# Will this change to a Trainium2 kernel pass its check?

The kernel runs 3 model parts in a row (dcn, ernie, nllbd) on the 8 cores of one Trainium2 chip. It is written with Tile and Bass and kept as a source tree under src/, which a build step joins into one file. The check builds it, runs it in the instruction-level simulator with the race detector on, and compares the outputs with a reference. The source before the change passes.

## The change

~~~diff
--- a/src/common/vectors.py
+++ b/src/common/vectors.py
@@ -1,23 +1,45 @@
 from concourse import mybir
 from src.common.stream import fetch
+STEP = 32
 class Vectors:
     def __init__(self, k, name, items, engine):
-        self.k, self.at, n = k, {}, 0
+        self.k, self.at, self.groups, moves = k, {}, [], []
         self.raw, self.tile = k.new(name + ".raw"), k.new(name + ".cols")
-        moves = []
         for key, views, m in items:
-            self.at[key] = n
+            if not self.groups or self.groups[-1][0] != m:
+                self.groups.append([m, 0])
+            g = len(self.groups) - 1
+            self.at[key] = g, self.groups[g][1]
             for v in views:
-                moves.append((self.raw[:, n : n + m], v.rearrange("(p m) -> p m", m=m)))
-                n += m
+                row = g * STEP + self.groups[g][1]
+                moves.append((self.raw[row : row + 1, : 128 * m], v.rearrange("(o n) -> o n", o=1)))
+                self.groups[g][1] += 1
+        self.first = [0]
+        for m, rows in self.groups:
+            self.first.append(self.first[-1] + m * even(rows))
         fetch(k.tc, engine, k.tc.alloc_semaphore(name.replace(".", "_")), moves, [self.raw])
-    def cast(self):
-        self.k.nc.vector.tensor_copy(self.tile[:], self.raw[:])
+    def cast(self, bank):
+        nc, n = self.k.nc, self.first[-1]
+        pt = self.k.arena.bank(bank, (128, n), mybir.dt.bfloat16, name="turn")
+        for g, (m, rows) in enumerate(self.groups):
+            for b in range(m):
+                at, src = self.first[g] + b * even(rows), self.raw[g * STEP : g * STEP + rows, b : 128 * m : m]
+                nc.tensor.transpose(pt[:, at : at + rows], src, self.k.ident[g * STEP : g * STEP + rows, g * STEP : g * STEP + rows])
+        for g, (m, rows) in enumerate(self.groups):
+            blocks = slice(self.first[g], self.first[g + 1])
+            out, src = (t[:, blocks].rearrange("p (m r) -> p m r", m=m)[:, :, :rows] for t in (self.tile, pt))
+            nc.vector.tensor_copy(out, src)
+    def place(self, key, index):
+        g, row = self.at[key]
+        view, b = divmod(index, self.groups[g][0])
+        return self.first[g] + b * even(self.groups[g][1]) + row + view
     def col(self, key, index=0):
-        i = self.at[key] + index
+        i = self.place(key, index)
         return self.tile[:, i : i + 1]
     def add(self, key, other, n):
-        a, b = self.at[key], self.at[other]
-        t = self.tile
-        self.k.nc.vector.tensor_tensor(t[:, a : a + n], t[:, a : a + n], t[:, b : b + n], op=mybir.AluOpType.add)
+        step, t = even(self.groups[self.at[key][0]][1]), self.tile
+        a, b = (t[:, i : i + step * (n - 1) + 1 : step] for i in (self.place(key, 0), self.place(other, 0)))
+        self.k.nc.vector.tensor_tensor(a, a, b, op=mybir.AluOpType.add)
+def even(n):
+    return n + n % 2
 
--- a/src/dcn/load.py
+++ b/src/dcn/load.py
@@ -11,7 +11,8 @@
         if i in which:
             engine.dma_start(out=t[:, half, :], in_=c.rows_of(k.ins["dcn_x"], tile, span(col, c.HALF)))
 def vectors(k, engine):
-    v = {n: k.ins[f"dcn_b_{n}"] for n in ("c0", "c1", "c2", "d1", "d2", "d3", "n")} | {"g": k.ins["dcn_g_n"]}
+    v = {n: k.ins[f"dcn_b_{n}"] for n in ("c0", "c1", "c2", "d2", "d3", "n")}
+    v |= {"g": k.ins["dcn_g_n"], "d1": k.ins["dcn_b_d1"]}
     k.dcn_vec = Vectors(k, "dcn.vec", [(n, [a], a.shape[0] // 128) for n, a in v.items()], engine)
 def turn(k, h):
     tiles, out = [k[f"dcn.n{i}"] for i in range(3)], k.new(("dcn.x0o", "dcn.x0p")[h])
--- a/src/dcn/plan.py
+++ b/src/dcn/plan.py
@@ -7,8 +7,8 @@
     ("dcn.n0", (c.LEAD, 2, c.HALF), BF16, "dcn.load", "dcn.load"),
     ("dcn.n1", (c.NEXT, 2, c.HALF), BF16, "dcn.load", "dcn.load"),
     ("dcn.n2", (c.NEXT, 2, c.HALF), BF16, "dcn.load", "dcn.load"),
-    ("dcn.vec.raw", (128, 36), BF16, "dcn.load", "dcn.load"),
-    ("dcn.vec.cols", (128, 36), F32, "dcn.load", "dcn.d3"),
+    ("dcn.vec.raw", (33, 1024), BF16, "dcn.load", "dcn.load"),
+    ("dcn.vec.cols", (128, 48), F32, "dcn.load", "dcn.d3"),
     ("dcn.x0o", BLOCK, BF16, "dcn.load", "dcn.d2"),
     ("dcn.x0p", BLOCK, BF16, "dcn.load", "dcn.d2"),
     ("dcn.x1o", BLOCK, BF16, "dcn.c0", "dcn.d2"),
--- a/src/ernie/plan.py
+++ b/src/ernie/plan.py
@@ -6,7 +6,7 @@
 BOTH = (128, 2 * c.KT, c.TOK)
 QKV, ATTN = "ernie.qkv", "late.attn"
 BUFFERS = [
-    ("ernie.vec.raw", (128, 16), BF16, "dcn.load", "dcn.d3"),
+    ("ernie.vec.raw", (4, 512), BF16, "dcn.load", "dcn.d3"),
     ("ernie.vec.cols", (128, 16), F32, "dcn.load", "late.mlp"),
     ("ernie.tab.n", (c.TILE, 4, c.DIM // 2), BF16, "dcn.load", "dcn.d3"),
     ("ernie.tab.d", (c.TILE, 4, c.DIM), BF16, "dcn.load", "dcn.d3"),
--- a/src/ernie/tables.py
+++ b/src/ernie/tables.py
@@ -23,7 +23,7 @@
     k.ernie_vec = Vectors(k, "ernie.vec", items, engine)
 def build(k, bank):
     nc = k.nc
-    k.ernie_vec.cast()
+    k.ernie_vec.cast(bank)
     dup, n, tab = k.new("ernie.tab.d"), k["ernie.tab.n"], k.new("ernie.tab")
     pairs = n[:].rearrange("p a (f o) -> p (a f) o", o=1).broadcast_to([c.TILE, 4 * c.DIM // 2, 2])
     nc.vector.tensor_copy(dup[:].rearrange("p a (f o) -> p (a f) o", o=2), pairs)
--- a/src/nllbd/plan.py
+++ b/src/nllbd/plan.py
@@ -7,11 +7,11 @@
 NORMS = ("g_a", "b_a", "g_c", "b_c", "g_m", "b_m")
 OWN = ("b_q", "b_k", "b_cq", "b_ck", "b_up")
 BIAS_ROWS = ("b_v", "b_cv", "b_o", "b_co", "b_down")
-ROWS = 8 * len(NORMS) + 4 + 4
+ROWS = 8 * len(NORMS) + 4 + 8
 SMALL = {"memory": ("ck", "cv"), "small": ("q", "k", "v", "o", "cq", "co")}
 MEM, RUN = "dcn.d3", "nllbd.run"
 BUFFERS = [
-    ("nllbd.vec.raw", (128, ROWS), BF16, "dcn.load", MEM),
+    ("nllbd.vec.raw", (65, 1024), BF16, "dcn.load", MEM),
     ("nllbd.vec.cols", (128, ROWS), F32, "dcn.load", RUN),
     ("nllbd.rows", (1, len(BIAS_ROWS), 128), BF16, "dcn.load", RUN),
     ("nllbd.tq", (c.POS, 1), F32, "dcn.load", MEM),
--- a/src/nllbd/tables.py
+++ b/src/nllbd/tables.py
@@ -5,9 +5,10 @@
 from src.nllbd import config as c
 from src.nllbd import plan
 ALU = mybir.AluOpType
-def fetch(k, engine):
+def vectors(k, engine):
     items = [(n, [k.ins["nllbd_" + n]], {"b_up": 4}.get(n, 8 if n in plan.NORMS else 1)) for n in plan.NORMS + plan.OWN]
     k.nllbd_vec = Vectors(k, "nllbd.vec", items, engine)
+def fetch(k, engine):
     rows, tq = k.new("nllbd.rows"), k.new("nllbd.tq")
     moves = [(rows[:, i, :], k.ins["nllbd_" + n].rearrange("(o n) -> o n", o=1)) for i, n in enumerate(plan.BIAS_ROWS)]
     places = 2 * np.arange(c.PART)[None, :] + np.arange(2)[:, None]
--- a/src/schedule.py
+++ b/src/schedule.py
@@ -51,8 +51,7 @@
         shared = [k[n][:] for n in landing] + [k.y0[:, :], k.y1[:, :]]
         me, other = Core(nc.sync), Core(nc.scalar)
         x = load.tiles(k)
-        load.fetch(k, x, 0, me, nc.sync, (0, 2))
-        load.fetch(k, x, 0, other, nc.scalar, (1,))
+        load.fetch(k, x, 0, me, nc.sync)
         load.fetch(k, x, 1, other, nc.scalar)
         load.vectors(k, nc.scalar)
         k.pipes = Pipes(tc)
@@ -88,42 +87,42 @@
     nc = k.nc
     warm.spin(k, 7, 36)
     load.turn(k, 0)
-    k.dcn_vec.cast()
+    load.turn(k, 1)
+    k.dcn_vec.cast(6)
     k.dcn_vec.add("d3", "n", dcn_config.KT)
-    c0 = cross.Layer(k, 0, [0, 1])
-    c0.part(0)
-    load.turn(k, 1)
-    c0.part(1)
-    c0.finish()
     ernie_tables.fetch(k, other, nc.scalar)
+    cross.layer(k, 0, [0, 1])
     deep.first(k, [2, 3, 4, 5])
     cross.layer(k, 1, [0, 1])
-    deep.share(k, "d2", k["dcn.h1o"], [2, 3])
+    nllbd_tables.vectors(k, nc.scalar)
+    deep.share(k, "d2", k["dcn.h1o"], [6, 7])
     nllbd_tables.fetch(k, nc.scalar)
     ernie, nllbd = ernie_plan.loads(k.ins, me), nllbd_plan.loads(k.ins, me)
     k.stream.follow(nllbd[:2] + ernie[:3])
     k.stream.depth = SLOW
     k.stream.follow(ernie[3:] + nllbd[2:])
-    cross.layer(k, 2, [0, 1])
-    second, h2 = deep.Own(k, "d2", k["dcn.h1o"], [4, 5], 2), k.new("dcn.h2o")
+    c2 = cross.Layer(k, 2, [0, 1])
+    c2.part(0)
+    second, h2 = deep.Own(k, "d2", k["dcn.h1o"], [2, 3], 2), k.new("dcn.h2o")
     second.product(0)
+    second.product(1)
+    c2.part(1)
+    c2.finish()
+    for bank in range(2):
+        second.close(bank)
+        deep.relu(k, second.acc, bank, "d2", h2)
     norm.center(k, 6)
-    second.product(1)
-    second.close(0)
-    deep.relu(k, second.acc, 0, "d2", h2)
-    second.close(1)
-    deep.relu(k, second.acc, 1, "d2", h2)
+    deep.share(k, "d3", h2, [4, 5])
     norm.variance(k, 7)
-    deep.share(k, "d3", h2, [2, 3])
-    third = deep.Own(k, "d3", h2, [0, 1, 4, 5], 1)
+    third = deep.Own(k, "d3", h2, [0, 1, 2, 3], 1)
     for m in range(dcn_config.KT):
         third.product(m)
-    norm.finish(k)
-    k.nllbd_vec.cast()
+    k.memory = memory.run(k, [4, 5])
+    steps(k.memory, 8)
+    k.nllbd_vec.cast(6)
     nllbd_tables.mask(k)
     ernie_tables.build(k, 6)
-    k.memory = memory.run(k, [2, 3])
-    steps(k.memory, 8)
+    norm.finish(k)
     for m in range(dcn_config.KT):
         third.close(m)
     warm.spin(k, 7, 40)
~~~

## Review

The first question is how src/schedule.py orders the loads before the change, and which engine each uses.

~~~text
$ cat -n src/schedule.py | sed -n '1,80p'
1	from contextlib import ExitStack
2	from concourse import mybir
3	from src.common import consts, norms, warm
4	from src.common.arena import Arena
5	from src.common.exchange import Exchange
6	from src.common.kernel import Kernel
7	from src.common.pipeline import Pipes
8	from src.common.spmd import Core
9	from src.common.stream import CALM, SLOT, SLOW, Stream
10	from src.dcn import config as dcn_config
11	from src.dcn import cross, deep, load, norm
12	from src.dcn import out as dcn_out
13	from src.dcn import plan as dcn_plan
14	from src.ernie import attention, mlp, oproj, qkv
15	from src.ernie import config as ernie_config
16	from src.ernie import out as ernie_out
17	from src.ernie import plan as ernie_plan
18	from src.ernie import tables as ernie_tables
19	from src.nllbd import config as nllbd_config
20	from src.nllbd import inputs, layer, memory
21	from src.nllbd import plan as nllbd_plan
22	from src.nllbd import tables as nllbd_tables
23	BF16 = mybir.dt.bfloat16
24	ET = mybir.EngineType
25	STAGES = [
26	    *("dcn.load", "dcn.c0", "dcn.d1", "dcn.c1", "dcn.d2", "dcn.d3", "ernie.qkv"),
27	    *("early.attn", "early.mlp", "nllbd.mem", "nllbd.run", "late.attn", "late.mlp"),
28	]
29	BESIDE = {
30	    "late.attn": {"early.attn", "early.mlp", "nllbd.mem", "nllbd.run"},
31	    "late.mlp": {"early.mlp", "nllbd.mem", "nllbd.run"},
32	}
33	RING = 27
34	def buffers():
35	    ring = [("ring", (128, RING * SLOT // 2), BF16, STAGES[0], STAGES[-1])]
36	    fixed = [(n, s, d, STAGES[0], STAGES[-1]) for n, s, d in consts.BUFFERS]
37	    return ring + fixed + dcn_plan.BUFFERS + ernie_plan.BUFFERS + nllbd_plan.BUFFERS
38	def shards():
39	    return dcn_config.shards() | ernie_config.shards() | nllbd_config.shards()
40	def run(tc, ins, outs):
41	    nc = tc.nc
42	    k = Kernel(tc, ins, outs)
43	    with ExitStack() as stack:
44	        k.arena = Arena(tc, STAGES, buffers(), BESIDE)
45	        k.arena.open(stack)
46	        k.y0 = nc.dram_tensor("y0_rank0", [1024, 1024], BF16)
47	        k.y1 = nc.dram_tensor("y1_rank0", [768, 1024], BF16)
48	        landing = dcn_plan.SHARED + ernie_plan.SHARED + nllbd_plan.SHARED
49	        for name in landing:
50	            k.new(name)
51	        shared = [k[n][:] for n in landing] + [k.y0[:, :], k.y1[:, :]]
52	        me, other = Core(nc.sync), Core(nc.scalar)
53	        x = load.tiles(k)
54	        load.fetch(k, x, 0, me, nc.sync, (0, 2))
55	        load.fetch(k, x, 0, other, nc.scalar, (1,))
56	        load.fetch(k, x, 1, other, nc.scalar)
57	        load.vectors(k, nc.scalar)
58	        k.pipes = Pipes(tc)
59	        k.stream = Stream(tc, k.arena.sbuf_pool, k.arena.where["ring"], RING, nc.sync)
60	        dcn = dcn_plan.loads(ins, me)
61	        k.stream.follow(dcn[:4])
62	        k.stream.depth = CALM
63	        k.stream.follow(dcn[4:])
64	        consts.build(k)
65	        k.exchange = stack.enter_context(Exchange(tc, sems=26, shared=shared))
66	        norms.load_tables(k)
67	        stages(k, me, other)
68	def stages(k, me, other):
69	    with k.tc.manual_schedule(engines={ET.PE, ET.Activation, ET.DVE, ET.Pool, ET.SP}):
70	        first_layer(k, me, other)
71	        early, late = ernie_config.EARLY, ernie_config.LATE
72	        qkv.own(k)
73	        steps(k.memory)
74	        k.stream.release("nllbd.memory")
75	        qkv.peer(k)
76	        rest = other_work(k, late)
77	        fill = lambda gap: steps(rest, FILL.get(gap, 0))
78	        front(k, early, fill)
79	        layer.run(k, [4, 5, 6, 7], fill, lambda: stored_early(k), lambda: stored_late(k, rest))
80	        k.exchange.finish()
~~~

The lines showed dcn vectors issued on nc.scalar before the manual schedule opens at line 69, and landing buffers opened first. The question now is the order of the first layer stage and the steps after it.

~~~text
$ cat -n src/schedule.py | sed -n '80,159p'
80	        k.exchange.finish()
81	FILL = {"mo": 3, "x1": 2, "pp": 3, "over": 4, "norm a": 2, "softmax 0": 2, "m0": 3, "y0": 2}
82	FILL |= {"norm c": 1, "softmax 1": 1, "m1": 3, "y1": 1, "norm m": 2, "hid": 1}
83	def steps(work, n=None):
84	    for _ in work if n is None else range(n):
85	        if n is not None:
86	            next(work, None)
87	def first_layer(k, me, other):
88	    nc = k.nc
89	    warm.spin(k, 7, 36)
90	    load.turn(k, 0)
91	    k.dcn_vec.cast()
92	    k.dcn_vec.add("d3", "n", dcn_config.KT)
93	    c0 = cross.Layer(k, 0, [0, 1])
94	    c0.part(0)
95	    load.turn(k, 1)
96	    c0.part(1)
97	    c0.finish()
98	    ernie_tables.fetch(k, other, nc.scalar)
99	    deep.first(k, [2, 3, 4, 5])
100	    cross.layer(k, 1, [0, 1])
101	    deep.share(k, "d2", k["dcn.h1o"], [2, 3])
102	    nllbd_tables.fetch(k, nc.scalar)
103	    ernie, nllbd = ernie_plan.loads(k.ins, me), nllbd_plan.loads(k.ins, me)
104	    k.stream.follow(nllbd[:2] + ernie[:3])
105	    k.stream.depth = SLOW
106	    k.stream.follow(ernie[3:] + nllbd[2:])
107	    cross.layer(k, 2, [0, 1])
108	    second, h2 = deep.Own(k, "d2", k["dcn.h1o"], [4, 5], 2), k.new("dcn.h2o")
109	    second.product(0)
110	    norm.center(k, 6)
111	    second.product(1)
112	    second.close(0)
113	    deep.relu(k, second.acc, 0, "d2", h2)
114	    second.close(1)
115	    deep.relu(k, second.acc, 1, "d2", h2)
116	    norm.variance(k, 7)
117	    deep.share(k, "d3", h2, [2, 3])
118	    third = deep.Own(k, "d3", h2, [0, 1, 4, 5], 1)
119	    for m in range(dcn_config.KT):
120	        third.product(m)
121	    norm.finish(k)
122	    k.nllbd_vec.cast()
123	    nllbd_tables.mask(k)
124	    ernie_tables.build(k, 6)
125	    k.memory = memory.run(k, [2, 3])
126	    steps(k.memory, 8)
127	    for m in range(dcn_config.KT):
128	        third.close(m)
129	    warm.spin(k, 7, 40)
130	    norm.output(k, third.acc)
131	def other_work(k, part):
132	    yield from attention.Attention(k, part, [(0, 1), (5, 6)], [2], [3]).steps()
133	    yield from oproj.run(k, part, [0, 1])
134	    yield from dcn_out.send(k, [0, 1])
135	    norms.load_tables(k)
136	    oproj.peer(k, part, 2)
137	    yield
138	    yield from mlp.up(k, part, [(2, 3), (0, 1)])
139	    yield from mlp.down(k, part, [[0, 1, 2, 3]] * 2)
140	    ernie_out.turn(k, part, [0, 1])
141	    k.done2 = ernie_out.send(k, part)
142	    k.stream.release(*("ernie." + n for n in ("o", "gate", "up", "down")))
143	    yield
144	def store(k, i, done, gathered, rows):
145	    body = lambda: k.nc.sync.dma_start(out=k.outs[i][rows, :], in_=gathered[rows, :])
146	    k.exchange.on_rank0([(*done, gathered[:, :])], [ET.SP], body)
147	def stored_early(k):
148	    store(k, 0, k.done0, k.y0, slice(0, 1024))
149	    store(k, 1, k.done1, k.y1, slice(0, 192))
150	def stored_late(k, rest):
151	    steps(rest)
152	    store(k, 1, k.done2, k.y1, slice(192, 768))
153	def front(k, part, fill):
154	    attn = attention.Attention(k, part, [(4,), (5,)], [6], [7]).steps()
155	    steps(attn, 1)
156	    attention.values(k, 0)
157	    steps(attn)
158	    fill("mo")
159	    steps(oproj.run(k, part, [4]))
~~~

The question here is how the arena in src/common/arena.py places buffers and banks.

~~~text
$ cat -n src/common/arena.py | sed -n '1,80p'
1	from concourse import bass, mybir
2	LIMIT = 207 * 1024
3	BANKS = 8
4	BANK_BYTES = 2048
5	def _size(shape, dtype):
6	    n = mybir.dt.size(dtype)
7	    for d in shape[1:]:
8	        n *= d
9	    return -(-n // 64) * 64
10	class Arena:
11	    def __init__(self, tc, stages, buffers, beside):
12	        self.tc, self.where, self.specs, self.when = tc, {}, {}, {}
13	        place = {name: i for i, name in enumerate(stages)}
14	        for name, shape, dtype, first, last in buffers:
15	            assert name not in self.specs, name
16	            self.specs[name] = (shape, dtype)
17	            used = set(stages[place[first] : place[last] + 1])
18	            self.when[name] = used, used.union(*(beside.get(s, ()) for s in used))
19	        self._place()
20	    def _meet(self, a, b):
21	        (a, near_a), (b, near_b) = self.when[a], self.when[b]
22	        return bool(a & near_b or b & near_a)
23	    def _place(self):
24	        size = {n: _size(*spec) for n, spec in self.specs.items()}
25	        for name in sorted(size, key=lambda n: (-size[n], n)):
26	            at = 0
27	            for lo, hi in sorted((self.where[o], self.where[o] + size[o]) for o in self.where if self._meet(o, name)):
28	                if at + size[name] <= lo:
29	                    break
30	                at = max(at, hi)
31	            self.where[name] = at
32	        self.top = max(self.where[n] + size[n] for n in size)
33	        assert self.top <= LIMIT, f"SBUF plan needs {self.top} bytes per partition: {sorted((-s, n) for n, s in size.items())[:50]}"
34	    def open(self, stack):
35	        self.sbuf_pool = stack.enter_context(self.tc.tile_pool(name="arena", bufs=1))
36	        self.psum_pool = stack.enter_context(self.tc.tile_pool(name="banks", bufs=1, space=bass.MemoryType.PSUM))
37	    def sb(self, name):
38	        shape, dtype = self.specs[name]
39	        return self.sbuf_pool.tile(list(shape), dtype, name=name.replace(".", "_"), offset=self.where[name])
40	    def bank(self, index, shape, dtype=mybir.dt.float32, name="acc"):
41	        assert _size(shape, dtype) <= BANK_BYTES and index < BANKS, (index, shape)
42	        return self.psum_pool.tile(list(shape), dtype, name=name, offset=index * BANK_BYTES)
~~~

Buffers are placed first fit by stage lifetime, and a bank is a pool tile at index times 2048 bytes. Two tile banks at issue are 6 and 7: src/schedule.py line 110 and 116 pass them to norm. The question now is whether norm.finish still reads a bank that the moved casts and ernie_tables.build take first.

~~~text
$ cat -n src/dcn/norm.py | sed -n '1,70p'
1	from concourse import mybir
2	from src.common import norms
3	from src.dcn import config as c
4	ALU = mybir.AluOpType
5	ACT = mybir.ActivationFunctionType
6	def center(k, bank):
7	    nc, x = k.nc, k["dcn.x3o"]
8	    own, send, cen, sq = (k.new("dcn." + n) for n in ("stat.o", "stat.s", "cen", "sq"))
9	    ps = norms.column_sums(k, bank, [x[:]], c.ROWS)
10	    nc.scalar.activation(own[:, 0, :], ps[:], ACT.Identity, scale=-1.0 / c.HALF)
11	    nc.vector.tensor_tensor(cen[:], x[:], norms.over(own[:, 0, :], c.KT), op=ALU.add)
12	    nc.vector.tensor_tensor(sq[:], cen[:], cen[:], op=ALU.mult)
13	    nc.scalar.activation(send[:, 0, :], ps[:], ACT.Identity, scale=1.0 / c.HALF)
14	def variance(k, bank):
15	    ps = norms.column_sums(k, bank, [k["dcn.sq"][:]], c.ROWS)
16	    own, send = k["dcn.stat.o"], k["dcn.stat.s"]
17	    k.nc.scalar.activation(send[:, 1, :], ps[:], ACT.Identity, scale=1.0 / c.HALF)
18	    k.exchange.swap([(k["dcn.stat.p"][:], send[:])])
19	    k.nc.scalar.activation(own[:, 1, :], ps[:], ACT.Identity, scale=1.0 / c.HALF)
20	def finish(k):
21	    nc, v = k.nc, k.dcn_vec
22	    both, ab = k.new("dcn.small"), k.new("dcn.ab")
23	    nc.vector.tensor_tensor(both[:, 0:2, :], k["dcn.stat.o"][:], k["dcn.stat.p"][:], op=ALU.add)
24	    d, var, sq = (both[:, i, :] for i in range(3))
25	    nc.vector.scalar_tensor_tensor(sq, d, 0.5, d, op0=ALU.mult, op1=ALU.mult)
26	    nc.vector.tensor_tensor(var, var, sq, op=ALU.add)
27	    norms.rstd(k, sq, var, c.EPS, scale=0.5, out=ab[:, 0, :])
28	    nc.vector.scalar_tensor_tensor(ab[:, 1, :], d, -0.5, ab[:, 0, :], op0=ALU.mult, op1=ALU.mult)
29	    t, out = k.new("dcn.t"), k.new("dcn.work")
30	    half = c.KT // 2
31	    for h in range(2):
32	        blocks = slice(h * half, (h + 1) * half)
33	        for op, i in ((ALU.mult, 0), (ALU.add, 1)):
34	            nc.vector.tensor_tensor(t[:, blocks], (t if i else k["dcn.cen"])[:, blocks], norms.over(ab[:, i, :], half), op=op)
35	        for m in range(h * half, (h + 1) * half):
36	            nc.scalar.activation(out[:, m, :], t[:, m, :], ACT.Identity, scale=v.col("g", m), bias=v.col("d3", m))
37	def output(k, acc):
38	    out, t = k.new("dcn.yo"), k["dcn.work"]
39	    for m in range(c.KT):
40	        k.nc.vector.tensor_tensor(out[:, m, :], acc(m), t[:, m, :], op=ALU.add)
41	    k.exchange.swap([(k["dcn.yp"][:, m, :], out[:, m, c.LEAD :]) for m in range(c.KT)])
~~~

Which banks does memory.run in src/nllbd/memory.py use, since it moves ahead of norm.finish?

~~~text
$ cat -n src/nllbd/memory.py | sed -n '1,70p'
1	from concourse import mybir
2	from src.nllbd import config as c
3	from src.nllbd import proj
4	BF16 = mybir.dt.bfloat16
5	def run(k, banks):
6	    nc, n, t = k.nc, k.stream.get("nllbd.mem"), k.new("nllbd.mem.t")
7	    for i in range(c.KT):
8	        pt = k.arena.bank(banks[i % 2], (128, c.MEM_TILES, 128), BF16, name="turn")
9	        for j in range(c.MEM_TILES):
10	            nc.tensor.transpose(pt[:, j, :], n[:, j, i :: c.KT], k.ident[:])
11	        (nc.scalar.copy if i % 2 else nc.vector.tensor_copy)(t[:, i, :], pt[:].rearrange("p t n -> p (t n)"))
12	        if i == c.KT - 1:
13	            k.stream.release("nllbd.mem")
14	        yield
15	    proj.heads(k, proj.small(k, "ck"), t, "b_ck", k.new("nllbd.ck")[:], banks[0])
16	    yield
17	    proj.rows(k, proj.small(k, "cv"), t, c.MEM_TILES, "b_cv", k.new("nllbd.cv")[:], banks[1])
18	    yield
~~~

Which items form ernie_vec in src/ernie/tables.py, and what does build open on its bank after the cast?

~~~text
$ cat -n src/ernie/tables.py | sed -n '1,50p'
1	import numpy as np
2	from concourse import mybir
3	from src.common.spmd import span
4	from src.common.stream import fetch as fetch_group
5	from src.common.vectors import Vectors
6	from src.ernie import config as c
7	BF16 = mybir.dt.bfloat16
8	ALU = mybir.AluOpType
9	def fetch(k, core, engine):
10	    n, tq = k.new("ernie.tab.n"), k.new("ernie.tq")
11	    moves = [
12	        (n[:, 2 * i + t, :], c.rows_of(k.ins[name], t * c.TILE, c.TILE, span(core.pair, 1)))
13	        for i, name in enumerate(("ernie_cos", "ernie_sin"))
14	        for t in range(2)
15	    ]
16	    rows = np.arange(c.HEADS * c.ROWS) % c.ROWS * c.STRIDE
17	    places = rows[None, :, None] + c.ROWS * c.STRIDE * np.arange(2) + np.arange(4)[:, None, None]
18	    table = k.nc.inline_tensor(places.astype(np.float32))
19	    moves.append((tq[:], table[span(core.pair, 1)].rearrange("o n e -> (o n) e")))
20	    fetch_group(k.tc, engine, k.tc.alloc_semaphore("ernie_tables"), moves, [n, tq])
21	    own, other = core.halves(c.HALF)
22	    items = [(n, [k.ins["ernie_" + n][span(at, c.HALF)] for at in (own, other)], c.KT) for n in ("g_a", "g_m")]
23	    k.ernie_vec = Vectors(k, "ernie.vec", items, engine)
24	def build(k, bank):
25	    nc = k.nc
26	    k.ernie_vec.cast()
27	    dup, n, tab = k.new("ernie.tab.d"), k["ernie.tab.n"], k.new("ernie.tab")
28	    pairs = n[:].rearrange("p a (f o) -> p (a f) o", o=1).broadcast_to([c.TILE, 4 * c.DIM // 2, 2])
29	    nc.vector.tensor_copy(dup[:].rearrange("p a (f o) -> p (a f) o", o=2), pairs)
30	    pt = k.arena.bank(bank, (128, 4, c.TILE), BF16, name="turn")
31	    for i in range(4):
32	        nc.tensor.transpose(pt[:, i, :], dup[:, i, :], k.ident[: c.TILE, : c.TILE])
33	    nc.scalar.copy(tab[:].rearrange("p a (t n) -> p (a t) n", t=2), pt[:])
34	    rotation(k)
35	    tk, mask, tq = k.new("ernie.tk"), k.new("ernie.mask"), k["ernie.tq"]
36	    nc.gpsimd.iota(tk[:], pattern=[[1, 4], [c.STRIDE, c.KEYS]], base=0, channel_multiplier=0, allow_small_or_imprecise_dtypes=True)
37	    for e in range(2):
38	        nc.vector.tensor_scalar(mask[:, e], tk[:], tq[:, e : e + 1], c.NEG, op0=ALU.is_gt, op1=ALU.mult)
39	def rotation(k):
40	    nc, r = k.nc, k.new("ernie.turn")
41	    view = r[:].rearrange("p (f o) -> p f o", o=2)
42	    nc.gpsimd.memset(r[:], 0.0)
43	    for at, fill, base in ((0, -1.0, -1), (1, 1.0, 0)):
44	        nc.gpsimd.affine_select(
45	            out=view[:, :, at], in_=view[:, :, at], pattern=[[-2, 64]], compare_op=ALU.not_equal, fill=fill, base=base, channel_multiplier=1
46	        )
~~~

In the printed lines norm.center and norm.variance read their sums before the moved casts and norm.finish reads no bank; norm.output reads the banks of third.acc after them. Open hazards are SBUF growth from wide raw buffers, and banks 4 and 5 kept by memory.run during qkv. Which banks do own and peer in src/ernie/qkv.py hold while the rest of k.memory runs between them on banks 4 and 5 of the change?

~~~text
$ cat -n src/ernie/qkv.py | sed -n '1,80p'
1	from concourse import mybir
2	from src.common import norms
3	from src.common.matmul import Accumulators, blocked, project
4	from src.ernie import config as c
5	F32 = mybir.dt.float32
6	ALU = mybir.AluOpType
7	KV, STAT, Q, ROT = 4, 5, (6, 7, 0, 1), (2, 3)
8	def own(k):
9	    k.new("ernie.gx"), k.new("ernie.sq")
10	    _scaled(k, 0, k["dcn.yo"][:, :, 64:])
11	    k.kv_acc = Accumulators(k, [KV], c.TOK, 2)
12	    k.q_acc = [Accumulators(k, [b], c.TOK, 2) for b in Q]
13	    _project(k, 0)
14	def _scaled(k, half, x):
15	    gx, sq = (k[n][:, half * c.KT : (half + 1) * c.KT, :] for n in ("ernie.gx", "ernie.sq"))
16	    norms.gain_and_square(k, x, gx, sq, lambda i: k.ernie_vec.col("g_a", half * c.KT + i))
17	def _project(k, half, kv=True, q=range(4)):
18	    first = half * c.KT
19	    how = dict(first=half == 0, last=half == 1)
20	    gx = k["ernie.gx"][:, first : first + c.KT]
21	    if kv:
22	        w = k.stream.get("ernie.kv")[:, half].rearrange("p m k c -> p k m c")
23	        project(k, k.kv_acc, range(2), [(w, 0, gx, c.KT)], **how)
24	    for g in q:
25	        w = blocked(k.stream.get(f"ernie.q.{half}")[:])
26	        project(k, k.q_acc[g], range(2), [(w, 0, gx, c.KT)], column=2 * g, **how)
27	def peer(k):
28	    nc = k.nc
29	    _scaled(k, 1, k["dcn.yp"][:])
30	    _project(k, 1, q=())
31	    r, tab = k.new("ernie.r"), k.new("ernie.tabr")
32	    ps = norms.column_sums(k, STAT, [k["ernie.sq"][:]], c.TOK)
33	    norms.rstd(k, r[:], ps[:], c.EPS, scale=1.0 / (2 * c.HALF))
34	    nc.vector.tensor_tensor(tab[:], k["ernie.tab"][:], norms.over(r[:], 2), op=ALU.mult)
35	    kv, copies, tmp = k.new("ernie.kv"), k.new("ernie.qs"), k.new("ernie.rope")
36	    nc.vector.tensor_tensor(kv[:, 1, :], k.kv_acc(1), r[:], op=ALU.mult)
37	    rope(k, kv[:, 0:1, :], k.kv_acc.tiles[0][:, 0:1, :], copies[:, 1, 0:1], tmp[:, 1, :, 0:1], ROT[1])
38	    k.stream.release("ernie.kv")
39	    kvall = k["ernie.kvall"]
40	    k.exchange.gather_half(lambda pair: kvall[:, pair], kv[:])
41	    q = k.new("ernie.q")
42	    for g in range(5):
43	        if g < 4:
44	            _project(k, 1, kv=False, q=(g,))
45	        if g:
46	            i, out = g - 1, q[:, :, 2 * g - 2 : 2 * g, :].rearrange("p s h n -> p h s n")
47	            rope(k, out, k.q_acc[i].tiles[0][:], copies[:, i % 2], tmp[:, i % 2], ROT[i % 2])
48	    k.stream.release("ernie.q.0", "ernie.q.1")
49	def rope(k, out, raw, copy, tmp, bank):
50	    nc, tab, n = k.nc, k["ernie.tabr"], raw.shape[1]
51	    cos, sin = (norms.over(tab[:, i, :], n) for i in range(2))
52	    nc.scalar.copy(copy, raw)
53	    rot = k.arena.bank(bank, (128, n, c.TOK), F32, name="rot")
54	    for i in range(n):
55	        nc.tensor.matmul(rot[:, i, :], lhsT=k["ernie.turn"][:], rhs=copy[:, i, :], start=i == 0, stop=i == n - 1)
56	    a, b = tmp[:, 0], tmp[:, 1]
57	    nc.vector.tensor_tensor(a, raw, cos, op=ALU.mult)
58	    nc.vector.tensor_tensor(b, rot[:], sin, op=ALU.mult)
59	    if len(out.shape) == 4:
60	        a, b = (x.rearrange("p h (s n) -> p h s n", n=c.ROWS) for x in (a, b))
61	    nc.vector.tensor_tensor(out, a, b, op=ALU.add)
~~~

How do Accumulators in src/common/matmul.py open tiles, and how does project set start and stop?

~~~text
$ cat -n src/common/matmul.py | sed -n '1,70p'
1	from concourse import mybir
2	F32 = mybir.dt.float32
3	def blocked(w):
4	    return w.rearrange("p k (m c) -> p k m c", c=128)
5	def strided(w, n):
6	    return w.rearrange("p k (c m) -> p k m c", m=n)
7	def project(k, accs, ms, parts, column=0, first=True, last=True, filled=None):
8	    nc = k.nc
9	    steps = [(w, w0 + kt, x, kt) for w, w0, x, n in parts for kt in range(n)]
10	    groups, at = [], 0
11	    for *_, n in parts:
12	        groups.append(steps[at : at + n])
13	        at += n
14	    for g, group in enumerate(groups):
15	        for m in ms:
16	            for i, (w, row, x, kt) in enumerate(group):
17	                stop = last and g == len(groups) - 1 and i == len(group) - 1 and accs.closes_bank(m)
18	                mm = nc.tensor.matmul(
19	                    accs(m),
20	                    lhsT=w[:, row, column + m],
21	                    rhs=x[:, kt],
22	                    start=first and g + i == 0 and accs.opens_bank(m),
23	                    stop=stop,
24	                )
25	                if stop and filled:
26	                    filled(mm)
27	class Accumulators:
28	    def __init__(self, k, banks, width, blocks, name="acc", used=None):
29	        per = 512 // width
30	        need = -(-blocks // per)
31	        self.blocks, self.used = blocks, used or width
32	        assert need <= len(banks), (blocks, banks)
33	        self.per, self.tiles = per, [k.arena.bank(b, (128, per, width), F32, name=name) for b in banks[:need]]
34	    def opens_bank(self, m):
35	        return m % self.per == 0
36	    def bank(self, m):
37	        return m // self.per
38	    def closes_bank(self, m):
39	        return m % self.per == self.per - 1 or m == self.blocks - 1
40	    def __call__(self, m):
41	        return self.tiles[m // self.per][:, m % self.per, : self.used]
~~~

What are the constants of src, to size the SBUF buffers?

~~~text
$ grep -rnE '^[A-Z][A-Z_, ]* = |^    \("const\.|Part\(|def (new|row_tiles|column_sums)' src
src/ernie/config.py:2:STRIDE = 4
src/ernie/config.py:3:TOK = 192
src/ernie/config.py:4:TILE = 96
src/ernie/config.py:5:HALF = 512
src/ernie/config.py:6:KT = HALF // 128
src/ernie/config.py:7:HEADS = 8
src/ernie/config.py:8:DIM = 128
src/ernie/config.py:9:ROWS = 16
src/ernie/config.py:10:UNITS = TOK // ROWS
src/ernie/config.py:11:KEYS = 32
src/ernie/config.py:12:KEY_TILES = TOK // KEYS
src/ernie/config.py:13:HIDDEN = 768
src/ernie/config.py:14:MT = HIDDEN // 128
src/ernie/config.py:15:SCALE = 0.088388348
src/ernie/config.py:16:EPS = 1e-6
src/ernie/config.py:17:NEG = -(2.0**30)
src/ernie/config.py:31:EARLY = Part("early", 0, 48, 3, (48,))
src/ernie/config.py:32:LATE = Part("late", 48, 144, 1, (72, 72))
src/ernie/tables.py:8:ALU = mybir.AluOpType
src/ernie/mlp.py:6:ALU = mybir.AluOpType
src/ernie/mlp.py:7:ACT = mybir.ActivationFunctionType
src/ernie/plan.py:6:BOTH = (128, 2 * c.KT, c.TOK)
src/ernie/plan.py:7:QKV, ATTN = "ernie.qkv", "late.attn"
src/ernie/plan.py:8:BUFFERS = [
src/ernie/plan.py:32:SHARED = ["ernie.kvall"]
src/ernie/qkv.py:6:ALU = mybir.AluOpType
src/ernie/qkv.py:7:KV, STAT, Q, ROT = 4, 5, (6, 7, 0, 1), (2, 3)
src/ernie/oproj.py:5:ALU = mybir.AluOpType
src/nllbd/proj.py:6:ACT = mybir.ActivationFunctionType
src/nllbd/proj.py:7:ALU = mybir.AluOpType
src/nllbd/config.py:1:POS = 96
src/nllbd/config.py:2:PART = POS // 2
src/nllbd/config.py:3:KT = 8
src/nllbd/config.py:4:DIM = 64
src/nllbd/config.py:5:HEADS = 2
src/nllbd/config.py:6:OWN = HEADS * DIM
src/nllbd/config.py:7:MEM = 384
src/nllbd/config.py:8:MEM_TILES = MEM // 128
src/nllbd/config.py:9:HIDDEN = 512
src/nllbd/config.py:10:SCALE = 0.125
(112 lines in all)
~~~

src/ernie/qkv.py opens kv_acc on bank 4 at line 11 and finishes it in peer at lines 30 to 37; src/schedule.py line 73 runs the rest of k.memory in between. Which bank does proj.heads open in src/nllbd/proj.py?

~~~text
$ cat -n src/nllbd/proj.py | sed -n '1,40p'
1	from concourse import mybir
2	from src.common.matmul import Accumulators, blocked, project
3	from src.nllbd import config as c
4	from src.nllbd import plan
5	F32 = mybir.dt.float32
6	ACT = mybir.ActivationFunctionType
7	ALU = mybir.AluOpType
8	def small(k, name):
9	    load = next(load for load, names in plan.SMALL.items() if name in names)
10	    return k.stream.get("nllbd." + load)[:, plan.SMALL[load].index(name)]
11	def heads(k, w, x, bias, out, bank):
12	    acc = Accumulators(k, [bank], x.shape[2], 1)
13	    project(k, acc, [0], [(blocked(w), 0, x, c.KT)])
14	    k.nc.scalar.activation(out, acc(0), ACT.Identity, bias=k.nllbd_vec.col(bias))
15	def rows(k, w, x, tiles, bias, out, bank):
16	    nc, blocks = k.nc, x.shape[1]
17	    n = x.shape[2] // tiles
18	    ps = k.arena.bank(bank, (n, tiles, c.OWN), F32, name="rows")
19	    row = k["nllbd.rows"][:, plan.BIAS_ROWS.index(bias), :]
20	    for t in range(tiles):
21	        nc.tensor.matmul(ps[:, t, :], lhsT=k.ones[0:1, :n], rhs=row, start=t == 0, stop=False)
22	        for i in range(blocks):
23	            stop = t == tiles - 1 and i == blocks - 1
24	            nc.tensor.matmul(ps[:, t, :], lhsT=x[:, i, t * n : (t + 1) * n], rhs=w[:, i, :], start=False, stop=stop)
25	    nc.scalar.copy(out, ps[:])
26	def output(k, step, w, x, bias, old, new, bank, fill):
27	    y, landed = k["nllbd.y"][:, step, :], k[f"nllbd.y{step}"]
28	    rows(k, w, x, 1, bias, y.rearrange("p (t n) -> p t n", t=1), bank)
29	    k.exchange.gather_all(landed[:], y)
30	    fill(f"y{step}")
31	    landed = landed[:].rearrange("p r n -> p (r n)")
32	    for engine, cols in ((k.nc.vector, slice(0, 640)), (k.nc.gpsimd, slice(640, 1024))):
33	        engine.tensor_tensor(new[:, cols], old[:, cols], landed[:, cols], op=ALU.add)
~~~

Which pages of docs describe tiles that overlap at a fixed offset, and a tile used after its slot was taken?

~~~text
$ grep -rnE 'offset=|overlap|released|deadlock|cycle of' docs
(library or docs, not printed)
~~~

proj.heads opens its accumulator on banks[0], now bank 4, and the grep in docs pointed to docs/trainium-docs/programming-models/02-tile.md lines 48 to 65. What does a tile on the bytes of an earlier tile wait for when that earlier tile is used again later?

~~~text
$ cat -n docs/trainium-docs/programming-models/02-tile.md | sed -n '40,75p'
(library or docs, not printed)
~~~

The Tile page states that the first write of an offset tile waits for the last use of the tiles that were written before it on its bytes. Exact SBUF placement stays uncomputed. Does the check refuse the bank 4 order between qkv.own, memory and qkv.peer?

## Verdict

1. The change turns vectors on PE, widens three raw buffers, reorders the first layer and hands memory.run banks [4, 5] instead of [2, 3].
2. Bank 4, which weighs most: nllbd KT is 8, so steps(k.memory, 8) takes the eight rounds of memory.py lines 7 to 14, each of three transposes. Its two projections run at schedule.py line 73, after qkv.own and before qkv.peer. qkv.py lines 7 and 11 open kv_acc on bank 4; own writes it with last false. Then memory.py line 15 gives heads banks[0], and proj.py line 12 opens an accumulator there. Before, that was bank 2, opened later by rope. Now the first write of heads on PE waits for the last use of kv_acc, but peer uses it at qkv.py lines 30, 36 and 37. Manual order puts those after heads. PE waits on itself: a cycle.
3. Bank 6: norm.center reads its sums before the moved nllbd and ernie casts, and norm.finish reads no bank. Closed.
4. Column layout: nllbd gives 8*6 + 4 + 4*2 = 60, ernie 4*4 = 16. Each fits cols. Closed.
5. SBUF: the exact first-fit top, and the base partition rule of transpose, were not worked out. Open, likely harmless.

Forecast: deadlock.

## The check

~~~text
tile_stack_dcn_ernie_nllbd.py: 39 modules, 1552 lines
E   concourse.bass_interp.DeadlockException: Deadlock detected!
E   Tile w_nllbd_down_2052 (needed by I-5129, InstRemoteWaitInc from src/common/stream.py:40) is waiting for a slot of tag 'offset=73728 bytes=8192 bufs=1 align_bytes=32' of pool 'arena' (bufs=1); live tiles on the bytes of that tag's free slots: w_ernie_kv_1040, w_nllbd_memory_1031.
E   Tile acc_1975 (needed by I-1976, InstMatmult from src/common/matmul.py:18) is waiting for a slot of tag 'offset=8192 bytes=2048 bufs=1 align_bytes=32' of pool 'banks' (bufs=1); all of that tag's slots are held by acc_1929.
E   If the tiles on a line above must be live at the same time, raise bufs= for their tag or give some of them another tag.
E   If tiles on the same bytes must be live at the same time, give one of them other bytes, for example with offset= or a larger ring window.
Core 0 deadlocked waiting for tile slot w_nllbd_down_2052 (space=SB, bytes=1048576, tag=Some("offset=73728 bytes=8192 bufs=1 align_bytes=32_arena_95")) in I-5129
Core 0 deadlocked waiting for tile slot acc_1975 (space=PSUM, bytes=262144, tag=Some("offset=8192 bytes=2048 bufs=1 align_bytes=32_banks_98")) in I-1976
(cores stuck: [0]; every core's waits and its program are in check.log)
1 failed
~~~

## Finding the cause

The run answered that the build refuses the order: acc_1975 at offset 8192, which is bank 4, waits for acc_1929. The fix keeps the new order and restores three bank lists. Does the kernel then build, and do the parts left open hold?

The message names acc_1975, first written by matmul I-1976 from src/common/matmul.py line 18, waiting for offset 8192, that is bank 4 (4 * 2048), held by acc_1929. src/ernie/qkv.py line 11 opens kv_acc on bank 4 in own and peer uses it at lines 30, 36 and 37. Between them src/schedule.py runs steps(k.memory), whose proj.heads opens an accumulator on banks[0]. The change made that bank 4 in memory.run(k, [4, 5]). The manual order puts heads before peer on PE, so the wait never ends; the ring tile in the message is likely stuck behind it. Banks 2 and 3 suit memory, but then third must leave them, so third returns to [0, 1, 4, 5] and the d3 share to [2, 3].

~~~diff
--- a/src/schedule.py
+++ b/src/schedule.py
@@ -112,12 +112,12 @@
         second.close(bank)
         deep.relu(k, second.acc, bank, "d2", h2)
     norm.center(k, 6)
-    deep.share(k, "d3", h2, [4, 5])
+    deep.share(k, "d3", h2, [2, 3])
     norm.variance(k, 7)
-    third = deep.Own(k, "d3", h2, [0, 1, 2, 3], 1)
+    third = deep.Own(k, "d3", h2, [0, 1, 4, 5], 1)
     for m in range(dcn_config.KT):
         third.product(m)
-    k.memory = memory.run(k, [4, 5])
+    k.memory = memory.run(k, [2, 3])
     steps(k.memory, 8)
     k.nllbd_vec.cast(6)
     nllbd_tables.mask(k)
~~~

The build likely orders all instructions, since rope opens banks 2 and 3 only after the memory projections, and the d3 share must wait for the relus that read banks 2 and 3 anyway. The check likely passes; a fault in the vector turn is the main remaining doubt.

~~~text
tile_stack_dcn_ernie_nllbd.py: 39 modules, 1552 lines
E   concourse.bass_interp.WorkerRaceCondition: Worker process crashed during simulation: 1 (exit code 1), 2 (exit code 1), 3 (exit code 1), 4 (exit code 1), 5 (exit code 1), 6 (exit code 1), 7 (exit code 1), 8 (exit code 1)
E   Worker 1 raised bass_rust.PsumBankConflict: PSUM bank conflict (core 0): PE WRITE(turn_351) and the earlier PE WRITE(turn_351) both use PSUM bank 6, partitions 0-31, and nothing orders them: the earlier instruction is PE instruction #128 and engine PE is only synchronized with PE instructions through #0. PSUM collision: two Tensor Engine matmuls from different row tiles (stationary operands at SBUF partitions 0 and 32, tiling mode 32x128) write the same PSUM bank quadrant (partitions 0-127 and 0-127) without ordering. The PE array runs different row tiles of one tiling mode concurrently; on trn2 this is NRT error 1004 (PSUM_COLLISION) at 4 or more fp32 columns per matmul and silently wrong sums at 1-2 columns. Order the two with a semaphore wait, or put them on different banks. (neuron-cc's scheduler fences such pairs, in a pass concourse does not run; Tile serializes the accesses to each PSUM bank.)
E   Prior Instruction I-355 :  PE Matmult out=[dt.bfloat16@turn_351_set+24:[[48, 128], [1, 7]]] in=[dt.bfloat16@const_ident_270_set:[[128, 7], [1, 7]], dt.bfloat16@dcn_vec_raw_133_set+3:[[1024, 7], [4, 128]]] start_tensor_calc=True stop_tensor_calc=True is_transpose=True tile_size=(32, 128) tile_position=(0, 0) ldweights=False  layer=timed_kernel
E   Current Instruction I-356 :  PE Matmult out=[dt.bfloat16@turn_351_set+32:[[48, 128], [1, 1]]] in=[dt.bfloat16@const_ident_270_set+4128:[[128, 1], [1, 1]], dt.bfloat16@dcn_vec_raw_133_set+32768:[[1024, 1], [8, 128]]] start_tensor_calc=True stop_tensor_calc=True is_transpose=True tile_size=(32, 128) tile_position=(32, 0) ldweights=False  layer=timed_kernel
E   Prior WRITE AP: PhysicalAccessPattern(ap=[[48, 128], [1, 1]], offset=31, dtype=dt.bfloat16, dynamic_ap_info=None, memref='turn_351', memsetref='turn_351_set', shape_register=None, bass_ap=None)
E   Current WRITE AP: PhysicalAccessPattern(ap=[[48, 128], [1, 1]], offset=32, dtype=dt.bfloat16, dynamic_ap_info=None, memref='turn_351', memsetref='turn_351_set', shape_register=None, bass_ap=None)
E   Prior Instruction Traceback:
E     File "test_sim_stack_dcn_ernie_nllbd.py", line 1161, in test_tile_stack_dcn_ernie_nllbd
E       _rtest()
E     File "test_sim_stack_dcn_ernie_nllbd.py", line 867, in test_tile_stack_dcn_ernie_nllbd
E       _ret = tile_stack_dcn_ernie_nllbd_kernel(tc, ins, outs)
E     File "src/main.py:5, in tile_stack_dcn_ernie_nllbd_kernel
E       schedule__run(tc, ins, outs)
E     File "src/schedule.py:66, in schedule__run
E       schedule__stages(k, me, other)
E     File "src/schedule.py:69, in schedule__stages
E       schedule__first_layer(k, me, other)
E     File "src/schedule.py:91, in schedule__first_layer
E       k.dcn_vec.cast(6)
E     File "src/common/vectors.py:27, in cast
E       nc.tensor.transpose(pt[:, at : at + rows], src, self.k.ident[g * common_vectors__STEP : g * common_vectors__STEP + rows, g * common_vectors__STEP : g * common_vectors__STEP + rows])
E   Current Instruction Traceback:
E     File "test_sim_stack_dcn_ernie_nllbd.py", line 1161, in test_tile_stack_dcn_ernie_nllbd
E       _rtest()
E     File "test_sim_stack_dcn_ernie_nllbd.py", line 867, in test_tile_stack_dcn_ernie_nllbd
E       _ret = tile_stack_dcn_ernie_nllbd_kernel(tc, ins, outs)
E     File "src/main.py:5, in tile_stack_dcn_ernie_nllbd_kernel
E       schedule__run(tc, ins, outs)
E     File "src/schedule.py:66, in schedule__run
E       schedule__stages(k, me, other)
E     File "src/schedule.py:69, in schedule__stages
E       schedule__first_layer(k, me, other)
E     File "src/schedule.py:91, in schedule__first_layer
E       k.dcn_vec.cast(6)
E     File "src/common/vectors.py:27, in cast
E       nc.tensor.transpose(pt[:, at : at + rows], src, self.k.ident[g * common_vectors__STEP : g * common_vectors__STEP + rows, g * common_vectors__STEP : g * common_vectors__STEP + rows])
E   (The other workers' errors are in this exception's `raised`, and on stderr.)
1 failed
~~~

The run answered that the bank order now builds, and showed a second fault: row tiles at partitions 0 and 32 write one bank unordered. Each group can get a bank of its own. Does that cure the PSUM conflict for the casts of dcn, nllbd and ernie?

The message names two PE transposes of turn_351 in bank 6, I-355 with tile_position (0, 0) and I-356 with (32, 0), both from src/common/vectors.py line 27. The first is the last of group 0 (7 rows of dcn_vec_raw), the second belongs to group 1, whose row starts at partition STEP = 32. By the message, the PE array runs different row tiles of one tiling mode concurrently, and nothing orders these two. The change set this off by transposing all groups into the one tile pt. nllbd has three groups, at partitions 0, 32 and 64, so it would fail likewise. With one bank per group, no two row tiles of a cast meet in a bank. The moments chosen leave 6 and 7 free for dcn, and 6, 7 and 2 for nllbd, whose memory turns on bank 2 are over.

~~~diff
--- a/src/common/vectors.py
+++ b/src/common/vectors.py
@@ -18,16 +18,17 @@
         for m, rows in self.groups:
             self.first.append(self.first[-1] + m * even(rows))
         fetch(k.tc, engine, k.tc.alloc_semaphore(name.replace(".", "_")), moves, [self.raw])
-    def cast(self, bank):
+    def cast(self, banks):
         nc, n = self.k.nc, self.first[-1]
-        pt = self.k.arena.bank(bank, (128, n), mybir.dt.bfloat16, name="turn")
+        assert len(banks) == len(self.groups), (banks, self.groups)
+        pts = [self.k.arena.bank(bank, (128, n), mybir.dt.bfloat16, name="turn") for bank in banks]
         for g, (m, rows) in enumerate(self.groups):
             for b in range(m):
                 at, src = self.first[g] + b * even(rows), self.raw[g * STEP : g * STEP + rows, b : 128 * m : m]
-                nc.tensor.transpose(pt[:, at : at + rows], src, self.k.ident[g * STEP : g * STEP + rows, g * STEP : g * STEP + rows])
+                nc.tensor.transpose(pts[g][:, at : at + rows], src, self.k.ident[g * STEP : g * STEP + rows, g * STEP : g * STEP + rows])
         for g, (m, rows) in enumerate(self.groups):
             blocks = slice(self.first[g], self.first[g + 1])
-            out, src = (t[:, blocks].rearrange("p (m r) -> p m r", m=m)[:, :, :rows] for t in (self.tile, pt))
+            out, src = (t[:, blocks].rearrange("p (m r) -> p m r", m=m)[:, :, :rows] for t in (self.tile, pts[g]))
             nc.vector.tensor_copy(out, src)
     def place(self, key, index):
         g, row = self.at[key]
--- a/src/ernie/tables.py
+++ b/src/ernie/tables.py
@@ -23,7 +23,7 @@
     k.ernie_vec = Vectors(k, "ernie.vec", items, engine)
 def build(k, bank):
     nc = k.nc
-    k.ernie_vec.cast(bank)
+    k.ernie_vec.cast([bank])
     dup, n, tab = k.new("ernie.tab.d"), k["ernie.tab.n"], k.new("ernie.tab")
     pairs = n[:].rearrange("p a (f o) -> p (a f) o", o=1).broadcast_to([c.TILE, 4 * c.DIM // 2, 2])
     nc.vector.tensor_copy(dup[:].rearrange("p a (f o) -> p (a f) o", o=2), pairs)
--- a/src/schedule.py
+++ b/src/schedule.py
@@ -88,7 +88,7 @@
     warm.spin(k, 7, 36)
     load.turn(k, 0)
     load.turn(k, 1)
-    k.dcn_vec.cast(6)
+    k.dcn_vec.cast([6, 7])
     k.dcn_vec.add("d3", "n", dcn_config.KT)
     ernie_tables.fetch(k, other, nc.scalar)
     cross.layer(k, 0, [0, 1])
@@ -119,7 +119,7 @@
         third.product(m)
     k.memory = memory.run(k, [2, 3])
     steps(k.memory, 8)
-    k.nllbd_vec.cast(6)
+    k.nllbd_vec.cast([6, 7, 2])
     nllbd_tables.mask(k)
     ernie_tables.build(k, 6)
     norm.finish(k)
~~~

The PSUM bank conflict in cast should be gone, since each group writes a bank of its own. The kernel likely builds and passes; the part that could still fail is a handover of bank 6, 7 or 2 between a cast and its neighbours on PE.

~~~text
tile_stack_dcn_ernie_nllbd.py: 39 modules, 1553 lines
Relative error of output 0 in the simulator: 4.452e-03
Relative error of output 1 in the simulator: 5.409e-03
Relative error of output 2 in the simulator: 6.410e-03
1 passed
~~~

## Why

The changed kernel failed at the build: acc_1975, at offset 8192 (bank 4), waited for acc_1929. In src/ernie/qkv.py, own opens kv_acc on bank 4 and peer still uses it. Between them src/schedule.py runs the rest of k.memory, whose proj.heads opens an accumulator on banks[0], which the change made 4; peer's matmuls come after it on PE. The first try restored three bank lists together and built; the runs do not isolate one list.

That try was forecast to pass, the base partition rule left open as likely harmless. In fact the dcn transposes from partitions 0 and 32 wrote bank 6 unordered, a PsumBankConflict; with one bank per group the check passed.

In these runs, heads between own and peer built on bank 2, outside kv_acc's bank 4, and deadlocked on bank 4.

Read before the verdict: src/schedule.py:1-80, src/schedule.py:80-159, src/common/arena.py:1-80, src/dcn/norm.py:1-70, src/nllbd/memory.py:1-70, src/ernie/tables.py:1-50, src/ernie/qkv.py:1-80, src/common/matmul.py:1-70, src/nllbd/proj.py:1-40, docs/trainium-docs/programming-models/02-tile.md:40-75.
